# Will this change to a Trainium2 kernel pass its check?

The kernel runs 4 model parts in a row (eva02, gmlpl, whispd, pythia410) on the 8 cores of one Trainium2 chip. It is written with Tile and Bass and kept as a source tree under src/, which a build step joins into one file. The check builds it, runs it in the instruction-level simulator with the race detector on, and compares the outputs with a reference. The source before the change passes.

## The change

~~~diff
--- a/src/eva02/attention.py
+++ b/src/eva02/attention.py
@@ -8,7 +8,6 @@
 class Pipeline:
     def __init__(self, env, p, k, wave, warmers=0):
         self.env, self.nc, self.p, self.k, self.w = env, env.nc, p, k, p.w[wave]
-        self.beside = {}
         self.warmers = warmers
         self.units = [(slot, h) for slot in c.WAVES[wave] for h in range(c.HEADS)]
         self.n = len(self.units)
@@ -92,17 +91,13 @@
                 self.maximum(0)
                 self.exponential(0)
                 self.scores(1)
-                if not self.beside:
-                    warm(self.env, self.s, self.k, 6)
+                warm(self.env, self.s, self.k, 8)
             if r + 1 < self.n:
                 self.maximum(r + 1)
                 self.exponential(r + 1)
             if r + 2 < self.n:
                 self.scores(r + 2)
-            if r in self.beside:
-                self.beside[r](self.s)
-            else:
-                self.env.fill.put(self.s) or warm(self.env, self.s, self.k, self.warmers)
+            self.env.fill.put(self.s) or warm(self.env, self.s, self.k, self.warmers)
             if r < self.n:
                 self.normalize(r)
                 self.transpose(r)
--- a/src/eva02/steps.py
+++ b/src/eva02/steps.py
@@ -7,7 +7,7 @@
 from src.eva02 import ffn, front, own
 def project(env, k, p):
     pairs, a = env.arena.pairs, env.arena
-    w = p.w["a"]
+    w, wb = p.w["a"], p.w["b"]
     with Section(env, "eva_front") as s:
         warm(env, s, k, 12)
         tabs = front.Tables(env, s, p, k)
@@ -18,48 +18,31 @@
         tabs.turn(ready)
         kr = front.Rotation(env, s, p, p.raw[:], p.kk[:], slice(0, c.TOKENS), a.pair(2, front.HALF), p.turnsin[0][:])
         qa = front.Rotation(env, s, p, w.raw[:], w.q[:], slice(0, 256), a.bank(3, 256), p.turnsin[1][:, :256])
+        qb = front.Rotation(env, s, p, wb.raw[:], wb.q[:], slice(256, 640), a.bank(1, 384), p.turnsin[0][:, :384])
         qa.swap(qraw, ready)
         kr.swap(raw, ready)
+        qbraw = front.queries(env, s, p, wb, 0, raw, None)
         kr.cosine(raw, tabs.done, on_pool=True)
         qa.cosine(qraw, tabs.done)
         qa.sine()
         kr.sine()
         qa.add()
         kr.add()
+        vdone = front.values(env, s, p, tabs.copied, ready)
+        qb.swap(qbraw)
+        qb.cosine(qbraw, tabs.done)
+        qb.sine(kr.done)
+        qb.add()
         s.keep(kr.done, p.raw, p.kk)
         s.keep(qa.done, w.raw, w.q)
-        s.keep(s.now("pe"), p.ht, p.wk, p.wq, p.rot, k.ident)
-        s.keep(raw, pairs[0])
+        s.keep(qb.done, wb.raw, wb.q)
+        s.keep(s.now("pe"), p.ht, p.wk, p.wq, p.wv, p.rot, k.ident)
+        s.keep(vdone, p.v, pairs[3], pairs[4])
+        s.keep([qb.read, qbraw], pairs[0])
         s.keep([qa.read, qraw], pairs[1])
         s.keep(kr.read, pairs[2])
-        s.keep(tabs.copied, pairs[3])
-        s.keep(ready, pairs[3], pairs[4])
-        s.keep(s.now("dve"), *p.turnsin, p.cos, p.sin, p.cols.cols, p.rot, p.bq8)
-class LateProjections:
-    def __init__(self, env, p, pipe):
-        self.env, self.p, self.pipe = env, p, pipe
-        pipe.beside = {0: self.values, 3: self.queries, 4: self.rotate}
-    def values(self, s):
-        done = front.values(self.env, s, self.p, None, None)
-        self.pipe.mixed[-1], s.bank7 = done, done
-        s.keep(done, self.p.v, *self.env.arena.pairs[3:5])
-        s.keep(s.now("pe"), self.p.ht, self.p.wv)
-    def queries(self, s):
-        wb = self.p.w["b"]
-        self.raw = front.queries(self.env, s, self.p, wb, 7, s.bank7, None)
-        s.bank7 = [s.bank7, self.raw]
-        s.keep(s.now("pe"), self.p.ht, self.p.wq)
-        s.keep(self.raw, wb.raw, self.p.bq8)
-    def rotate(self, s):
-        p, wb = self.p, self.p.w["b"]
-        qb = front.Rotation(self.env, s, p, wb.raw[:], wb.q[:], slice(256, 640), self.env.arena.bank(7, 384), p.turnsin[0][:, :384])
-        qb.swap(self.raw, s.bank7)
-        qb.cosine(self.raw, None)
-        qb.sine()
-        qb.add()
-        s.bank7 = [s.bank7, qb.read]
-        s.keep(qb.done, wb.raw, wb.q, p.turnsin[0], p.cos, p.sin, self.env.arena.pairs[4])
-        s.keep(qb.swapped, p.rot)
+        s.keep(qb.done, *p.turnsin, p.cos, p.sin, p.cols.cols)
+        s.keep(vdone, p.cols.cols, p.bq8)
 def columns(env, k, *sets):
     with Section(env, "columns") as s:
         free = None
--- a/src/schedule.py
+++ b/src/schedule.py
@@ -33,7 +33,6 @@
 def program(env, k, stream, e, g, w, q):
     ea, eb, ga, gb = e.w["a"], e.w["b"], g.w["a"], g.w["b"]
     pa, pb = Pipeline(env, e, k, "a", 2), Pipeline(env, e, k, "b", 2)
-    eva.LateProjections(env, e, pa)
     e.cols2.clear(env)
     w.cols.clear(env)
     eload.first(env, e, stream)
@@ -43,10 +42,10 @@
     eva.project(env, k, e)
     Source(env, w, k, env.fill)
     eload.third(env, e, stream)
+    gload.weights(env, g, stream)
     with meet(env, "a", ea.land[:]) as m:
         eva.attend(env, pa)
         m.scatter(ea.part[:], a=16)
-    gload.weights(env, g, stream)
     eva.columns(env, k, e.cols2, w.cols)
     k.select(env)
     with meet(env, "a", ea.rows[:]) as m:
@@ -120,6 +119,7 @@
     pload.ffn_weights(env, q, stream)
     pythia.turn_keys(env, k, q, pcache.CHUNKS[:3])
     eva.columns(env, k, q.cols)
+    pcache.clear(env, q)
     with meet(env, "b", env.y0[2:5], gb.rows[:]) as m:
         eva.finish(env, k, e, "b", 1)
         m.gather(eb.out[:], TO_DRAM, a=16)
@@ -134,7 +134,6 @@
     with meet(env, "a", w.y[:]) as m:
         whisp.finish(env, k, w)
         m.gather(w.y2own[:], whisp.TO_ALL)
-    pcache.clear(env, q)
     gmlp.project_main(env, k, g, "b")
     gmlp.norm_gate(env, k, g, "b")
     pcache.tables(env, q)
~~~

## Review

The diff calls front.values(env, s, p, tabs.copied, ready), front.queries with bank 0, and Rotation.sine(kr.done). Starting from steps.py, whose project is changed: how do the unchanged lines around the hunk set ready, raw, qraw, and which pairs and sections surround them?

~~~text
$ cat -n src/eva02/steps.py | sed -n '1,80p'
1	from concourse.mybir import ActivationFunctionType as Act
2	from src.common import shared_stats
3	from src.common.rows import turn_slots
4	from src.common.section import Section, wait
5	from src.common.warm import prime, warm
6	from src.eva02 import config as c
7	from src.eva02 import ffn, front, own
8	def project(env, k, p):
9	    pairs, a = env.arena.pairs, env.arena
10	    w = p.w["a"]
11	    with Section(env, "eva_front") as s:
12	        warm(env, s, k, 12)
13	        tabs = front.Tables(env, s, p, k)
14	        normed = front.norm(env, s, p, {4: tabs.columns})
15	        tabs.expand()
16	        ready = front.turn(env, s, p, k, normed, tabs)
17	        raw, qraw = front.keys_queries(env, s, p, w, ready)
18	        tabs.turn(ready)
19	        kr = front.Rotation(env, s, p, p.raw[:], p.kk[:], slice(0, c.TOKENS), a.pair(2, front.HALF), p.turnsin[0][:])
20	        qa = front.Rotation(env, s, p, w.raw[:], w.q[:], slice(0, 256), a.bank(3, 256), p.turnsin[1][:, :256])
21	        qa.swap(qraw, ready)
22	        kr.swap(raw, ready)
23	        kr.cosine(raw, tabs.done, on_pool=True)
24	        qa.cosine(qraw, tabs.done)
25	        qa.sine()
26	        kr.sine()
27	        qa.add()
28	        kr.add()
29	        s.keep(kr.done, p.raw, p.kk)
30	        s.keep(qa.done, w.raw, w.q)
31	        s.keep(s.now("pe"), p.ht, p.wk, p.wq, p.rot, k.ident)
32	        s.keep(raw, pairs[0])
33	        s.keep([qa.read, qraw], pairs[1])
34	        s.keep(kr.read, pairs[2])
35	        s.keep(tabs.copied, pairs[3])
36	        s.keep(ready, pairs[3], pairs[4])
37	        s.keep(s.now("dve"), *p.turnsin, p.cos, p.sin, p.cols.cols, p.rot, p.bq8)
38	class LateProjections:
39	    def __init__(self, env, p, pipe):
40	        self.env, self.p, self.pipe = env, p, pipe
41	        pipe.beside = {0: self.values, 3: self.queries, 4: self.rotate}
42	    def values(self, s):
43	        done = front.values(self.env, s, self.p, None, None)
44	        self.pipe.mixed[-1], s.bank7 = done, done
45	        s.keep(done, self.p.v, *self.env.arena.pairs[3:5])
46	        s.keep(s.now("pe"), self.p.ht, self.p.wv)
47	    def queries(self, s):
48	        wb = self.p.w["b"]
49	        self.raw = front.queries(self.env, s, self.p, wb, 7, s.bank7, None)
50	        s.bank7 = [s.bank7, self.raw]
51	        s.keep(s.now("pe"), self.p.ht, self.p.wq)
52	        s.keep(self.raw, wb.raw, self.p.bq8)
53	    def rotate(self, s):
54	        p, wb = self.p, self.p.w["b"]
55	        qb = front.Rotation(self.env, s, p, wb.raw[:], wb.q[:], slice(256, 640), self.env.arena.bank(7, 384), p.turnsin[0][:, :384])
56	        qb.swap(self.raw, s.bank7)
57	        qb.cosine(self.raw, None)
58	        qb.sine()
59	        qb.add()
60	        s.bank7 = [s.bank7, qb.read]
61	        s.keep(qb.done, wb.raw, wb.q, p.turnsin[0], p.cos, p.sin, self.env.arena.pairs[4])
62	        s.keep(qb.swapped, p.rot)
63	def columns(env, k, *sets):
64	    with Section(env, "columns") as s:
65	        free = None
66	        for cols in sets:
67	            wait(env.nc.tensor, free)
68	            free = cols.turn(env, k.ident, s)
69	            s.keep(free, cols.cols, env.arena.pairs[3])
70	def pieces(env, n):
71	    if n:
72	        with Section(env, "pieces") as s:
73	            env.fill.put(s, n)
74	def attend(env, pipe, rounds=None):
75	    with Section(env, "eva_attend") as s:
76	        pipe.use(s)
77	        pipe.run(rounds) if rounds else pipe.finish()
78	def own_rows(env, k, p, wave, pair, idle=0):
79	    with Section(env, f"eva_own_{wave}") as s:
80	        warm(env, s, k, idle)
~~~

Lines 17-37 show qa and kr built by front.Rotation, with kr holding p.turnsin[0][:]; the added qb takes its first 384 columns as well. Line 16 takes ready from front.turn, and line 17 takes raw and qraw from front.keys_queries. From the front calls: what does front.py put on which engine in values, queries and Rotation, and with what waits?

~~~text
$ cat -n src/eva02/front.py | sed -n '82,161p'
82	        else:
83	            wait(nc.vector, turned[kt])
84	            ready.append(s.dve(nc.vector.tensor_scalar(out=p.ht[:, kt, :], in0=ps, scalar1=g, scalar2=b, op0=Alu.mult, op1=Alu.add)))
85	    s.keep(turned[-1], *p.x, *p.xn)
86	    s.keep(ready, p.ga)
87	    return ready
88	def keys_queries(env, s, p, w, ready):
89	    nc, a = env.nc, env.arena
90	    ps, pq = a.pair(0, HALF), a.bank(2, w.n * 128)
91	    t0 = w.slots[0] * 128
92	    for kt in range(c.KT):
93	        wait(nc.tensor, ready[:3], ready[kt])
94	        for h in range(2):
95	            mm = nc.tensor.matmul(ps[:, h, :], lhsT=p.wk[:, kt, :], rhs=p.ht[:, kt, h * HALF:(h + 1) * HALF], start=kt == 0, stop=kt == c.KT - 1)
96	        if kt == c.KT - 1:
97	            t = s.pe(mm)
98	        mm = nc.tensor.matmul(pq, lhsT=p.wq[:, kt, :], rhs=p.ht[:, kt, t0:t0 + w.n * 128], start=kt == 0, stop=kt == c.KT - 1)
99	    wait(nc.scalar, t)
100	    raw = s.act(nc.scalar.activation(out=p.raw[:].rearrange("p (h n) -> p h n", h=2), in_=ps, func=Act.Identity, bias=p.cols("b_k")))
101	    wait(nc.vector, s.pe(mm))
102	    qraw = s.dve(nc.vector.tensor_scalar(out=w.raw[:], in0=pq, scalar1=p.cols("b_q"), scalar2=0.125, op0=Alu.add, op1=Alu.mult))
103	    return raw, qraw
104	class Rotation:
105	    def __init__(self, env, s, p, src, dst, cols, ps, tmp):
106	        self.env, self.s, self.p, self.src, self.dst, self.cols, self.ps, self.tmp = env, s, p, src, dst, cols, ps, tmp
107	        self.two = len(ps.shape) == 3
108	    def view(self, t):
109	        return t.rearrange("p (h n) -> p h n", h=2) if self.two else t
110	    def swap(self, raw, free=None):
111	        nc = self.env.nc
112	        wait(nc.tensor, raw, free)
113	        if self.two:
114	            for h in range(2):
115	                mm = nc.tensor.matmul(self.ps[:, h, :], lhsT=self.p.rot[:], rhs=self.src[:, h * HALF:(h + 1) * HALF], start=True, stop=True)
116	        else:
117	            mm = nc.tensor.matmul(self.ps, lhsT=self.p.rot[:], rhs=self.src, start=True, stop=True)
118	        self.swapped = self.s.pe(mm)
119	    def cosine(self, raw, tables, on_pool=False):
120	        nc = self.env.nc
121	        engine, mark = (nc.gpsimd, self.s.pool) if on_pool else (nc.vector, self.s.dve)
122	        wait(engine, raw, tables)
123	        self.first = mark(engine.tensor_tensor(out=self.dst, in0=self.src, in1=self.p.cos[:, self.cols], op=Alu.mult))
124	    def sine(self, before=None):
125	        nc = self.env.nc
126	        wait(nc.vector, self.swapped, before)
127	        self.read = self.s.dve(nc.vector.tensor_tensor(out=self.view(self.tmp), in0=self.ps, in1=self.view(self.p.sin[:, self.cols]), op=Alu.mult))
128	    def add(self):
129	        wait(self.env.nc.vector, self.first, self.read)
130	        self.done = self.s.dve(self.env.nc.vector.tensor_tensor(out=self.dst, in0=self.dst, in1=self.tmp, op=Alu.add))
131	        return self.done
132	def queries(env, s, p, w, bank, free, ready):
133	    nc = env.nc
134	    t0, n = w.slots[0] * 128, w.n * 128
135	    ps = env.arena.bank(bank, n)
136	    wait(nc.tensor, free, ready)
137	    for kt in range(c.KT):
138	        mm = nc.tensor.matmul(ps, lhsT=p.wq[:, kt, :], rhs=p.ht[:, kt, t0:t0 + n], start=kt == 0, stop=kt == c.KT - 1)
139	    wait(nc.scalar, s.pe(mm))
140	    return s.act(nc.scalar.activation(out=w.raw[:], in_=ps, func=Act.Identity, scale=0.125, bias=p.bq8[:]))
141	def values(env, s, p, free, ready):
142	    nc, a = env.nc, env.arena
143	    wait(nc.tensor, free, ready)
144	    for i in range(c.SLOTS):
145	        ps = a.bank(6 + i // 4, 512)[:, (i % 4) * 128:(i % 4 + 1) * 128]
146	        for kt in range(c.KT):
147	            mm = nc.tensor.matmul(ps, lhsT=p.ht[:, kt, i * 128:(i + 1) * 128], rhs=p.wv[:, kt, :], start=kt == 0, stop=kt == c.KT - 1)
148	        if i == 3:
149	            t = s.pe(mm)
150	    wait(nc.scalar, t)
151	    a1 = s.act(nc.scalar.copy(p.v[:, 0:4, :].rearrange("p i e -> p (i e)"), a.bank(6)))
152	    wait(nc.scalar, s.pe(mm))
153	    return s.act(nc.scalar.copy(p.v[:, 4, :], a.bank(7, 128)))
~~~

front.py 132-153 shows queries waiting for free and ready on the tensor engine, then reading p.bq8 on scalar after a wait for the last matmul, and values writing banks 6 and 7 from p.ht and p.wv. Rotation.sine is on vector. From the bq8 read: which engine writes bq8, rot, cos and sin in Tables, and what do ready and tabs.copied cover?

~~~text
$ cat -n src/eva02/front.py | sed -n '1,80p'
1	from concourse.mybir import AluOpType as Alu
2	from concourse.mybir import ActivationFunctionType as Act
3	from src.common.norm import row_apply, row_stats
4	from src.common.section import wait
5	from src.eva02 import config as c
6	ON_ACT = (1, 3, 5)
7	HALF = c.TOKENS // 2
8	def norm(env, s, p, beside):
9	    nc, out = env.nc, []
10	    for i in range(c.SLOTS):
11	        buf = p.ln1[i]
12	        t = row_stats(env, s, buf, p.x[i][:], c.EPS)
13	        if i < c.SLOTS - 1:
14	            wait(nc.vector, buf.aggregated)
15	            u = s.dve(nc.vector.tensor_scalar(out=buf.mv[:, 0:1], in0=buf.mv[:, 0:1], scalar1=-1.0, scalar2=None, op0=Alu.mult))
16	            wait(nc.gpsimd, t, u)
17	            t = s.pool(nc.gpsimd.tensor_tensor(out=buf.mv[:, 0:1], in0=buf.mv[:, 0:1], in1=buf.mv[:, 1:2], op=Alu.mult))
18	            wait(nc.scalar, t)
19	            out.append(s.act(nc.scalar.activation(out=p.xn[i][:], in_=p.x[i][:], func=Act.Identity, scale=buf.mv[:, 1:2], bias=buf.mv[:, 0:1])))
20	            s.keep(out[-1], buf.mv)
21	        else:
22	            out.append(row_apply(env, s, buf, p.xn[i][:], p.x[i][:], t))
23	        if i in beside:
24	            beside[i]()
25	    return out
26	class Tables:
27	    def __init__(self, env, s, p, k):
28	        self.env, self.s, self.p, self.k = env, s, p, k
29	        self.rows_turned = p.cols.turn_pe(env, k.ident, s)
30	    def expand(self):
31	        nc, p, s = self.env.nc, self.p, self.s
32	        self.expanded = []
33	        for i in range(2):
34	            for two in range(2):
35	                dst = p.csx[:, i].rearrange("p s (h e two) -> p s h e two", h=c.HEADS, two=2)[:, :, :, :, two]
36	                src = p.cs[:, i].unsqueeze(2).to_broadcast([128, c.SLOTS, c.HEADS, 32])
37	                t = s.pool(nc.gpsimd.tensor_copy(dst, src))
38	            self.expanded.append(t)
39	        s.keep(t, p.cs)
40	    def turn(self, ready):
41	        nc, p, s = self.env.nc, self.p, self.s
42	        for i in range(2):
43	            ps = self.env.arena.bank16(6 + i, c.TOKENS)
44	            wait(nc.tensor, self.expanded[i], ready[6 + i])
45	            for j, tile in enumerate(c.ORDER):
46	                tr = nc.tensor.transpose(ps[:, j * 128:(j + 1) * 128], p.csx[:, i, tile, :], self.k.ident[:])
47	            u = s.pe(tr)
48	            wait(nc.vector, u)
49	            self.done = self.copied = s.dve(nc.vector.tensor_copy((p.cos, p.sin)[i][:], ps))
50	        s.keep(u, p.csx)
51	    def columns(self):
52	        nc, p, s = self.env.nc, self.p, self.s
53	        s.keep(s.dve(nc.vector.tensor_copy(p.ga[:], p.ga16[:])), p.ga16)
54	        ct = p.cols.turn_dve(self.env, s, self.rows_turned)
55	        wait(nc.vector, ct)
56	        self.bq8 = s.dve(nc.vector.tensor_scalar(out=p.bq8[:], in0=p.cols("b_q"), scalar1=0.125, scalar2=None, op0=Alu.mult))
57	        pairs = p.rot[:].rearrange("p (e two) -> p e two", two=2)
58	        ident = self.k.ident[:].rearrange("p (e two) -> p e two", two=2)
59	        nc.vector.tensor_scalar_mul(pairs[:, :, 0], ident[:, :, 1], -1.0)
60	        self.free = s.dve(nc.vector.tensor_copy(pairs[:, :, 1], ident[:, :, 0]))
61	def turn(env, s, p, k, normed, tables):
62	    nc, a = env.nc, env.arena
63	    turned = [None] * c.KT
64	    def block(kt, i):
65	        tr = nc.tensor.transpose(a.bank16(kt, c.TOKENS)[:, i * 128:(i + 1) * 128], p.xn[i][:, kt::c.KT], k.ident[:])
66	        if i == c.SLOTS - 1:
67	            turned[kt] = s.pe(tr)
68	    for i in range(c.SLOTS):
69	        wait(nc.tensor, normed[i])
70	        for kt in range(6):
71	            block(kt, i)
72	    wait(nc.tensor, tables.free)
73	    for kt in (6, 7):
74	        for i in range(c.SLOTS):
75	            block(kt, i)
76	    ready = []
77	    for kt in range(c.KT):
78	        ps, g, b = a.bank16(kt, c.TOKENS), p.ga[:, 0, kt:kt + 1], p.ga[:, 1, kt:kt + 1]
79	        if kt in ON_ACT:
80	            wait(nc.scalar, turned[kt], tables.free)
~~~

In steps.py the added values call reads p.wv, the added queries call writes wb.raw, and qb reads wb.raw and writes wb.q; the lines that place these tiles are not yet printed. From these names: where are wv, bq8, turnsin and raw placed, and where do pcache.clear, gload.weights and third lie?

~~~text
$ grep -rnE '\bwv\b|bq8|turnsin|\braw\b|def (clear|weights|third|second|first)\b|\.beside|bank7|mixed|pcache\.|gload\.|eload\.' src
src/gmlpl/steps.py:49:        mixed = spatial.mix(env, s, p, k, w, (4, 5, 6), normed, ps_done)
src/gmlpl/steps.py:50:        s.keep(mixed, pairs[2], pairs[3], w.u)
src/gmlpl/steps.py:52:            t = output.partial(env, s, p, w, slice(1, 192, 2), 96, 0, p.part3, mixed)
src/gmlpl/pieces.py:23:        wait(nc.vector, t, s.bank7)
src/gmlpl/load.py:3:def weights(env, p, stream, after=None):
src/gmlpl/spatial.py:40:    mixed = []
src/gmlpl/spatial.py:50:        mixed.append(s.dve(nc.vector.tensor_tensor(out=w.u[:, m, :], in0=ps, in1=w.u[:, m, :], op=Alu.mult)))
src/gmlpl/spatial.py:52:    return mixed
src/schedule.py:39:    eload.first(env, e, stream)
src/schedule.py:41:    eload.second(env, e, stream)
src/schedule.py:45:    eload.third(env, e, stream)
src/schedule.py:49:    gload.weights(env, g, stream)
src/schedule.py:98:    pload.keys(env, q, stream, pcache.CHUNKS[:3])
src/schedule.py:110:    pload.keys(env, q, stream, pcache.CHUNKS[3:])
src/schedule.py:121:    pythia.turn_keys(env, k, q, pcache.CHUNKS[:3])
src/schedule.py:137:    pcache.clear(env, q)
src/schedule.py:140:    pcache.tables(env, q)
src/schedule.py:141:    pythia.turn_keys(env, k, q, pcache.CHUNKS[3:])
src/common/warm.py:7:    wait(env.nc.tensor, s.bank7)
src/common/warm.py:23:            wait(self.env.nc.tensor, s.bank7)
src/common/warm.py:25:            s.bank7 = [s.bank7, t]
src/common/section.py:29:        self.lines, self.kept, self.bank7 = env.lines, {}, None
src/common/columns.py:13:    def clear(self, env):
src/pythia410/attention.py:26:def weights(env, s, p, k, banks, ready, free=None):
src/pythia410/cache.py:25:def clear(env, p):
src/eva02/front.py:56:        self.bq8 = s.dve(nc.vector.tensor_scalar(out=p.bq8[:], in0=p.cols("b_q"), scalar1=0.125, scalar2=None, op0=Alu.mult))
src/eva02/front.py:100:    raw = s.act(nc.scalar.activation(out=p.raw[:].rearrange("p (h n) -> p h n", h=2), in_=ps, func=Act.Identity, bias=p.cols("b_k")))
src/eva02/front.py:102:    qraw = s.dve(nc.vector.tensor_scalar(out=w.raw[:], in0=pq, scalar1=p.cols("b_q"), scalar2=0.125, op0=Alu.add, op1=Alu.mult))
src/eva02/front.py:103:    return raw, qraw
src/eva02/front.py:110:    def swap(self, raw, free=None):
src/eva02/front.py:112:        wait(nc.tensor, raw, free)
src/eva02/front.py:119:    def cosine(self, raw, tables, on_pool=False):
src/eva02/front.py:122:        wait(engine, raw, tables)
src/eva02/front.py:140:    return s.act(nc.scalar.activation(out=w.raw[:], in_=ps, func=Act.Identity, scale=0.125, bias=p.bq8[:]))
src/eva02/front.py:147:            mm = nc.tensor.matmul(ps, lhsT=p.ht[:, kt, i * 128:(i + 1) * 128], rhs=p.wv[:, kt, :], start=kt == 0, stop=kt == c.KT - 1)
src/eva02/plan.py:12:        self.wk, self.wq, self.wv = (t(f"e_w{n}", [128, c.KT, c.COLS]) for n in "kqv")
src/eva02/plan.py:17:        self.raw = t("e_rawk", [128, c.TOKENS])
src/eva02/plan.py:19:        self.turnsin = [t("e_turnsin0", [128, c.TOKENS])]
src/eva02/plan.py:34:        self.turnsin.append(t("e_turnsin1", [128, 384]))
src/eva02/plan.py:35:        self.bq8 = t("e_bq8", [128, 1], F32)
(73 lines in all)
~~~

front.py 43-49 shows copied set by the bank 6 and bank 7 copies on vector, which values waits for, and line 56 sets bq8 on vector before the ready writes. plan.py lines 12, 17, 19, 34 and 35 place wv, raw, turnsin and bq8. Which tiles follow them or share their bytes?

~~~text
$ cat -n src/eva02/plan.py | sed -n '1,75p'
1	from src.common.arena import F32
2	from src.common.columns import Columns
3	from src.common.norm import NormBuffers, STATS
4	from src.eva02 import config as c
5	class Plan:
6	    def __init__(self, env, k):
7	        a, s = env.arena, env.src
8	        t = a["front"].take
9	        self.x = [t(f"e_x{i}", [128, c.D]) for i in range(c.SLOTS)]
10	        self.xn = [t(f"e_xn{i}", [128, c.D]) for i in range(c.SLOTS)]
11	        self.ht = t("e_ht", [128, c.KT, c.TOKENS])
12	        self.wk, self.wq, self.wv = (t(f"e_w{n}", [128, c.KT, c.COLS]) for n in "kqv")
13	        self.cs = t("e_cs", [128, 2, c.SLOTS, 32])
14	        self.csx = t("e_csx", [128, 2, c.SLOTS, 128])
15	        self.ga16 = t("e_ga16", [128, 2, c.KT])
16	        self.ga = t("e_ga", [128, 2, c.KT], F32)
17	        self.raw = t("e_rawk", [128, c.TOKENS])
18	        self.ln1 = [NormBuffers(a["front"], f"e_ln1_{i}", 128, c.D, k.power) for i in range(c.SLOTS)]
19	        self.turnsin = [t("e_turnsin0", [128, c.TOKENS])]
20	        a["front"].rewind()
21	        self.wgu = t("e_wgu", [128, c.KT, 2, c.FF])
22	        self.wdown = t("e_wdown", [c.FFW, c.FFK, c.D])
23	        t = a["main"].take
24	        self.brow = [None, t("e_brow1", [1, c.D])]
25	        self.bgu = t("e_bgu", [1, 2, c.FF])
26	        self.silu = [t(f"e_silu{i}", [128, c.FF]) for i in range(2)]
27	        vec = [(n, s("eva02_" + n), 128) for n in ("g_m", "b_m")] + [(n, s("eva02_" + n), c.FFW) for n in ("g_hid", "b_hid")]
28	        self.cols2 = Columns(env, a["main"], "e2", 6, vec)
29	        env.main_free = a["main"].at
30	        self.brow[0] = t("e_brow0", [1, c.D])
31	        self.cos = t("e_cos", [128, c.TOKENS])
32	        self.sin = t("e_sin", [128, c.TOKENS])
33	        self.rot = t("e_rot", [128, 128])
34	        self.turnsin.append(t("e_turnsin1", [128, 384]))
35	        self.bq8 = t("e_bq8", [128, 1], F32)
36	        self.kk = t("e_kk", [128, c.TOKENS])
37	        self.v = t("e_v", [128, c.SLOTS, c.COLS])
38	        self.neg = [t(f"e_neg{i}", [128, 1], F32) for i in range(2)]
39	        self.sum = [t(f"e_sum{i}", [128, 1], F32) for i in range(2)]
40	        self.p = [t(f"e_p{i}", [128, c.TOKENS]) for i in range(2)]
41	        self.pt = [t(f"e_pt{i}", [128, c.TOKENS]) for i in range(2)]
42	        self.wo = t("e_wo", [128, c.D])
43	        self.w = {w: Wave(env, a["wave_" + w], k, w) for w in c.WAVES}
44	        self.cols = Columns(env, a["main"], "e", 6, [(n, s("eva02_" + n), 128) for n in ("b_q", "b_k", "b_v")])
45	class Wave:
46	    def __init__(self, env, zone, k, w):
47	        t, n, own = zone.take, len(c.WAVES[w]), c.own_rows(w)
48	        self.name, self.slots, self.own, self.n = w, c.WAVES[w], own, n
49	        self.land = t(f"e_land_{w}", [128, n, c.D])
50	        self.rows = t(f"e_rows_{w}", [128, n, c.D])
51	        self.ht = t(f"e_ht2_{w}", [128, c.KT, n * 128])
52	        self.part = t(f"e_part_{w}", [128, n, c.D])
53	        self.raw = t(f"e_raw_{w}", [128, n * 128])
54	        self.q = t(f"e_q_{w}", [128, n * 128])
55	        self.mixt = t(f"e_mixt_{w}", [128, n * 128])
56	        self.xo = t(f"e_xo_{w}", [own, c.D])
57	        self.x1 = t(f"e_x1_{w}", [own, c.D], F32)
58	        self.xn = t(f"e_xn2_{w}", [own, c.D])
59	        self.ln = NormBuffers(zone, f"e_ln2_{w}", own, c.D, k.power)
60	        self.hid = t(f"e_hid_{w}", [128, n, c.FF])
61	        self.hst = t(f"e_hst_{w}", [128, n, STATS], F32)
62	        self.st_rows = t(f"e_str_{w}", [n * STATS, 128], F32)
63	        self.st_all = t(f"e_sta_{w}", [n * STATS, 8, 128], F32)
64	        self.mv = t(f"e_mv_{w}", [128, n, 2], F32)
65	        self.hidt = t(f"e_hidt_{w}", [c.FFW, c.FFK, n * 128])
66	        self.out = env.arena["link"].take(f"e_out_{w}", [own, c.D])
~~~

schedule.py lines 39-49 list first, second, third and the weights load moved by the diff. In which order do loads, clears, project and columns stand in the program?

~~~text
$ cat -n src/schedule.py | sed -n '1,75p'
1	from concourse import mybir
2	from concourse.mybir import dt
3	from src.common.constants import Constants
4	from src.common.env import Env
5	from src.common.exchange import SPREAD, STATS, meet
6	from src.common.stream import Stream
7	from src.common.warm import Fill
8	from src.eva02 import config as ec
9	from src.eva02 import load as eload
10	from src.eva02 import steps as eva
11	from src.eva02.attention import Pipeline
12	from src.eva02.pieces import Pieces as EvaPieces
13	from src.eva02.plan import Plan as EvaPlan
14	from src.gmlpl import config as gc
15	from src.gmlpl import load as gload
16	from src.gmlpl import steps as gmlp
17	from src.gmlpl.pieces import Pieces as GmlpPieces
18	from src.gmlpl.plan import Plan as GmlpPlan
19	from src.pythia410 import cache as pcache
20	from src.pythia410 import config as pc
21	from src.pythia410 import load as pload
22	from src.pythia410 import steps as pythia
23	from src.pythia410.plan import Plan as PythiaPlan
24	from src.whispd import config as wc
25	from src.whispd import enter as wenter
26	from src.whispd import load as wload
27	from src.whispd import steps as whisp
28	from src.whispd.plan import Plan as WhispPlan
29	from src.whispd.source import Source
30	ZONES = (("const", 1792), ("front", 43520), ("main", 22528), ("wave_a", 33920), ("wave_b", 44288), ("side", 58496), ("link", 8192))
31	ORDERED = {mybir.EngineType.PE, mybir.EngineType.Activation, mybir.EngineType.DVE, mybir.EngineType.Pool}
32	TO_DRAM = "R (b a) d -> S b (R a) d"
33	def program(env, k, stream, e, g, w, q):
34	    ea, eb, ga, gb = e.w["a"], e.w["b"], g.w["a"], g.w["b"]
35	    pa, pb = Pipeline(env, e, k, "a", 2), Pipeline(env, e, k, "b", 2)
36	    eva.LateProjections(env, e, pa)
37	    e.cols2.clear(env)
38	    w.cols.clear(env)
39	    eload.first(env, e, stream)
40	    wload.mask(env, w)
41	    eload.second(env, e, stream)
42	    wload.source(env, w, stream)
43	    eva.project(env, k, e)
44	    Source(env, w, k, env.fill)
45	    eload.third(env, e, stream)
46	    with meet(env, "a", ea.land[:]) as m:
47	        eva.attend(env, pa)
48	        m.scatter(ea.part[:], a=16)
49	    gload.weights(env, g, stream)
50	    eva.columns(env, k, e.cols2, w.cols)
51	    k.select(env)
52	    with meet(env, "a", ea.rows[:]) as m:
53	        eva.attend(env, pb, 3)
54	        eva.own_rows(env, k, e, "a", pb)
55	        m.gather(ea.xn[:], SPREAD, a=16)
56	    wload.attention_weights(env, w, stream, after=ea.x1)
57	    with meet(env, "b", eb.land[:]) as m:
58	        eva.attend(env, pb)
59	        m.scatter(eb.part[:], a=16)
60	    with meet(env, "a", ea.st_all[:]) as m:
61	        eva.gate(env, k, e, "a")
62	        m.gather(ea.st_rows[:], STATS)
63	    wload.ffn_weights(env, w, stream, after=ea.ht)
64	    with meet(env, "b", eb.rows[:]) as m:
65	        eva.own_rows(env, k, e, "b", 2)
66	        m.gather(eb.xn[:], SPREAD, a=16)
67	    with meet(env, "a", ea.land[:]) as m:
68	        eva.down(env, k, e, "a")
69	        m.scatter(ea.part[:], a=16)
70	    eva.gate(env, k, e, "b", [0])
71	    with meet(env, "a", ga.rows[:], env.y0[0:2]) as m:
72	        eva.finish(env, k, e, "a", 2)
73	        gmlp.norm_rows(env, g, "a", ea.out)
74	        m.gather(ga.xn[:], SPREAD, a=16)
75	        m.gather(ea.out[:], TO_DRAM, a=16)
~~~

plan.py rewinds front at line 20, so wgu and wdown share front with x; main_free marks the position before brow0. schedule.py line 49 loads gmlpl weights after attend, and the diff moves that before it. From GmlpPlan: which zone holds the weights?

~~~text
$ cat -n src/gmlpl/plan.py | sed -n '1,60p'
1	from concourse import bass
2	from src.common.arena import F32
3	from src.common.columns import Columns
4	from src.common.norm import NormBuffers, STATS
5	from src.gmlpl import config as c
6	class Plan:
7	    def __init__(self, env, k):
8	        a, s = env.arena, env.src
9	        t = a["front"].take
10	        env.gmlp_weights = a["front"].at
11	        self.win = t("g_win", [128, c.KT, 2, c.CH])
12	        self.wout = t("g_wout", [128, c.CK, c.D])
13	        self.wpos = t("g_wpos", [128, c.TILES, c.TOKENS])
14	        self.wt = t("g_wt", [128, c.TILES, c.TOKENS])
15	        self.gs = t("g_gs", [128, c.CH])
16	        self.bs = t("g_bs", [128, c.CH])
17	        self.v = [t(f"g_v{i}", [128, c.CH]) for i in range(c.TILES)]
18	        t = a["link"].take
19	        self.bv = t("g_bv", [1, c.CH])
20	        self.bpos = t("g_bpos", [1, c.TOKENS])
21	        self.bout = t("g_bout", [1, c.D])
22	        me = env.rank_on(env.nc.sync)
23	        vec = [(n, s("gmlpl_" + n + "0"), 128) for n in ("g_a", "b_a")]
24	        vec += [("b_u", env.ins["gmlpl_b_in0"][bass.ds(me * c.CH, c.CH)], 128)]
25	        self.cols = Columns(env, a["link"], "g", 6, vec)
26	        for w in c.WAVES:
27	            a["wave_" + w].rewind()
28	        self.w = {w: Wave(env, a["wave_" + w], k, w) for w in c.WAVES}
29	        self.part3 = a["wave_a"].take("g_part3", [96, c.D])
30	class Wave:
31	    def __init__(self, env, zone, k, w):
32	        t, n = zone.take, len(c.WAVES[w])
33	        self.name, self.tiles, self.n = w, c.WAVES[w], n
34	        self.tokens = slice(self.tiles[0] * 128, self.tiles[-1] * 128 + 128)
35	        self.part = t(f"g_part_{w}", [128, n, c.D])
36	        self.xn = t(f"g_xn_{w}", [c.OWN, c.D])
37	        self.out = t(f"g_out_{w}", [c.OWN, c.D])
38	        self.ln = NormBuffers(zone, f"g_ln_{w}", c.OWN, c.D, k.power)
39	        self.rows = t(f"g_rows_{w}", [128, n, c.D])
40	        self.ht = t(f"g_ht_{w}", [128, c.KT, n * 128])
41	        self.land = t(f"g_land_{w}", [128, n, c.D])
42	        self.u = t(f"g_u_{w}", [128, c.CK, n * 128])
43	        self.vst = t(f"g_vst_{w}", [128, n, STATS], F32)
44	        self.st_rows = t(f"g_str_{w}", [n * STATS, 128], F32)
45	        self.st_all = t(f"g_sta_{w}", [n * STATS, 8, 128], F32)
46	        self.mv = t(f"g_mv_{w}", [128, n, 2], F32)
~~~

plan.py line 20 shows front rewound, and schedule.py line 45 runs third after project. Hazards so far: overwrite of front tiles, pair overlap, and one argument fewer in qb.swap, while qb.sine gains one and qb.cosine has tabs.done in place of None. From env.arena and the takes in plan.py: how does arena order a tile that is placed over older bytes, and what are pairs?

~~~text
$ cat -n src/common/arena.py | sed -n '1,75p'
1	from concourse import mybir
2	BF16, F32, U8 = mybir.dt.bfloat16, mybir.dt.float32, mybir.dt.uint8
3	WIDTH = {BF16: 2, F32: 4, U8: 1}
4	BASE = 16512
5	TOP = 229312
6	HOME = (0, 0, 1, 1, 2, 2, 3, 4)
7	class Zone:
8	    def __init__(self, nc, name, start, end):
9	        self.nc, self.name, self.start, self.end, self.at, self.high = nc, name, start, end, start, start
10	    def take(self, name, shape, dtype=BF16):
11	        size = WIDTH[dtype]
12	        for n in shape[1:]:
13	            size *= n
14	        size = (size + 31) // 32 * 32
15	        assert self.at + size <= self.end, f"zone {self.name}: {name} needs {size} bytes, {self.end - self.at} left"
16	        tensor = self.nc.alloc_sbuf_tensor_at(name, list(shape), dtype, offset=self.at)
17	        self.at += size
18	        self.high = max(self.high, self.at)
19	        return tensor
20	    def rewind(self, to=None):
21	        self.at = self.start if to is None else to
22	class Arena:
23	    def __init__(self, nc, zones):
24	        self.nc = nc
25	        assert nc.sbuf_base <= BASE
26	        self.slab = nc.alloc_sbuf_tensor("arena", [128, TOP - nc.sbuf_base], U8)
27	        at, self.zones = BASE, {}
28	        for name, size in zones:
29	            self.zones[name] = Zone(nc, name, at, at + size)
30	            at += size
31	        assert at <= TOP, f"zones reach {at - TOP} bytes past the end"
32	        self.pairs = [nc.alloc_psum_tensor(f"banks{i}", [128, 1 + (i < 3), 512], F32) for i in range(5)]
33	    def __getitem__(self, name):
34	        return self.zones[name]
35	    def homes(self, banks):
36	        return [self.pairs[i] for i in sorted({HOME[b] for b in banks})]
37	    def bank(self, i, n=512, rows=128):
38	        return self.pairs[HOME[i]][:rows, i % 2 if i < 6 else 0, :n]
39	    def bank16(self, i, n=1024, rows=128):
40	        return self.pairs[HOME[i]][:].bitcast(BF16)[:rows, i % 2 if i < 6 else 0, :n]
41	    def pair(self, i, n=512, rows=128):
42	        return self.pairs[i][:rows, :, :n]
~~~

GmlpPlan lines 9-17 continue front after wgu and wdown, so win to v can share bytes with ht, wq, wv and turnsin0; arena.py places fixed offsets without waits. HOME lines 6 and 38 give bank 7 its own pair 4. From s.keep in steps.py: what do keep, now and the end of a Section order?

~~~text
$ cat -n src/common/section.py | sed -n '1,80p'
1	from collections import namedtuple
2	Tick = namedtuple("Tick", "line n")
3	class Line:
4	    def __init__(self, tc, name, step=1):
5	        self.sem, self.step, self.n = tc.alloc_semaphore(name), step, 0
6	    def mark(self, inst):
7	        inst.then_inc(self.sem, self.step)
8	        self.n += self.step
9	        return Tick(self, self.n)
10	    @property
11	    def now(self):
12	        return Tick(self, self.n)
13	def flat(ticks):
14	    for t in ticks:
15	        if isinstance(t, (list, tuple)) and not isinstance(t, Tick):
16	            yield from flat(t)
17	        elif t is not None:
18	            yield t
19	def wait(engine, *ticks):
20	    top = {}
21	    for t in flat(ticks):
22	        if t.n > top.get(t.line, 0):
23	            top[t.line] = t.n
24	    for line, n in top.items():
25	        engine.wait_ge(line.sem, n)
26	class Section:
27	    def __init__(self, env, name):
28	        self.env, self.name, self.done = env, name, {}
29	        self.lines, self.kept, self.bank7 = env.lines, {}, None
30	    def __enter__(self):
31	        for line in self.lines.values():
32	            line.n = 0
33	        self.guard = self.env.tc.tile_critical(name=self.name, done=self.done)
34	        self.guard.__enter__()
35	        return self
36	    def __exit__(self, *error):
37	        if error[0] is None:
38	            for (_, line), (tensor, n) in self.kept.items():
39	                self.done.setdefault((line.sem, n), []).append(tensor[:])
40	            for line in self.lines.values():
41	                if line.n:
42	                    self.done.setdefault((line.sem, line.n), [])
43	        return self.guard.__exit__(*error)
44	    def pe(self, inst):
45	        return self.lines["pe"].mark(inst)
46	    def act(self, inst):
47	        return self.lines["act"].mark(inst)
48	    def dve(self, inst):
49	        return self.lines["dve"].mark(inst)
50	    def pool(self, inst):
51	        return self.lines["pool"].mark(inst)
52	    def now(self, name):
53	        return self.lines[name].now
54	    def keep(self, ticks, *tensors):
55	        for tick in flat([ticks]):
56	            for tensor in tensors:
57	                key = tensor.name, tick.line
58	                if tick.n > self.kept.get(key, (None, 0))[1]:
59	                    self.kept[key] = tensor, tick.n
~~~

The pcache.clear move in the diff raises a fourth hazard, a clear over bytes still read by eva.finish, gmlp or whisp. Which tiles does the pythia410 plan place, and over which rewound zones?

~~~text
$ grep -rnE 'a\["|rewind|\bt\(f?"|memset|def |Section\(|main_free|gmlp_weights' src/pythia410/plan.py
6:    def __init__(self, env, k):
8:        zone = a["wave_a"]
9:        zone.rewind()
13:        zone.rewind(env.block_diagonal)
15:        a["front"].rewind()
16:        self.vc = a["front"].take("p_vc", [128, c.B, c.COLS])
17:        self.brow = [a["front"].take(f"p_brow{i}", [1, c.D]) for i in range(2)]
18:        assert a["front"].at <= env.gmlp_weights
19:        zone = a["side"]
20:        zone.rewind()
22:        self.wqkv = t("p_wqkv", [128, c.KT, 3, c.COLS])
23:        self.wo = t("p_wo", [128, c.D])
24:        self.bqkv = t("p_bqkv", [1, 3, c.COLS])
25:        self.cs = t("p_cs", [c.B, 2, c.ROT])
26:        self.tab = t("p_tab", [c.B, 2, 4, c.ROT])
27:        self.ha = t("p_ha", [128, c.KT, c.B])
28:        self.hm = t("p_hm", [128, c.KT, c.B])
32:        zone.rewind(env.whisp_outputs)
33:        self.wup = t("p_wup", [128, c.KT, c.FF])
34:        self.wdown = t("p_wdown", [128, c.FK, c.D])
35:        self.hid = t("p_hid", [128, c.FK, c.B])
36:        zone = a["main"]
37:        zone.rewind(env.main_free)
39:        self.part = t("p_part", [c.B, c.D])
40:        self.land = t("p_land", [c.B, 1, c.D])
42:        zone.rewind(env.whisp_y[1])
43:        self.x = t("p_x", [c.B, c.D])
44:        self.xn = t("p_xn", [c.B, c.D])
46:        self.rt = t("p_rt", [c.B, 4, 4, c.ROT], F32)
47:        self.qkv = t("p_qkv", [c.B, 3, c.COLS])
48:        self.vt = t("p_vt", [128, c.B])
49:        self.neg = t("p_neg", [2 * c.B, 1], F32)
50:        self.sum = t("p_sum", [2 * c.B, 1], F32)
51:        self.p = t("p_p", [2 * c.B, c.KEYS])
52:        self.pt = t("p_pt", [128, 2 * c.B])
53:        self.pn = t("p_pn", [1, 2 * c.B])
54:        self.new = t("p_new", [128, c.B], F32)
55:        self.mixt = t("p_mixt", [128, c.B])
56:        self.yown = t("p_yown", [c.OWN, c.D])
57:        self.y = t("p_y", [c.B, c.D])
~~~

In section.py, keep records a tick for each tensor and line, and __exit__ enters it in the done dict that was passed to tile_critical. The plan grep shows wave_a rewound to env.block_diagonal, with no clear body. From that name, the clear and attend: where is block_diagonal set, what is cleared, and how does Pipeline begin mixed?

~~~text
$ grep -rnE 'block_diagonal|memset|diag|self\.mixed|eva02_|getattr|def (third|second|first|weights|clear|use)\b|e_wait|wgu\b' src
src/gmlpl/load.py:3:def weights(env, p, stream, after=None):
src/gmlpl/spatial.py:15:        diag = p.wt[:, j, j * 128:(j + 1) * 128]
src/gmlpl/spatial.py:17:        t = s.pool(nc.gpsimd.affine_select(out=diag, in_=diag, pattern=[[1, 128]], compare_op=Alu.is_ge, fill=0.0, base=0, channel_multiplier=-1))
src/main.py:8:def tile_stack_eva02_gmlpl_whispd_pythia410_kernel(tc, ins, outs):
src/NAME:1:stack_eva02_gmlpl_whispd_pythia410
src/schedule.py:169:        env.block_diagonal = env.arena["wave_a"].end - 9216
src/common/constants.py:13:        nc.gpsimd.memset(self.ident32[:], 1.0)
src/common/constants.py:16:        nc.vector.memset(self.ones[:], 1.0)
src/common/constants.py:17:        nc.vector.memset(self.power[:], -0.5)
src/common/constants.py:23:                nc.vector.memset(wide[:], 0.0)
src/common/columns.py:13:    def clear(self, env):
src/common/columns.py:14:        env.nc.vector.memset(self.rows[:], 0.0)
src/whispd/plan.py:75:        t, start = zone.take, env.block_diagonal
src/whispd/load.py:24:    nc.gpsimd.memset(p.mask[:], 0.0)
src/pythia410/plan.py:12:        assert zone.at <= env.block_diagonal
src/pythia410/plan.py:13:        zone.rewind(env.block_diagonal)
src/pythia410/attention.py:26:def weights(env, s, p, k, banks, ready, free=None):
src/pythia410/cache.py:25:def clear(env, p):
src/pythia410/cache.py:26:    env.nc.vector.memset(p.qd[:], 0.0)
src/build.py:6:module's names by string (globals(), getattr on a module), assignments to another module's names.
src/build.py:52:            if ours and (n not in self.tree.body or getattr(n, "level", 0)):
src/build.py:85:        at = f"{path_of(self.name)}:{getattr(n, 'lineno', 0)}"
src/build.py:116:            outer = [*a.defaults, *filter(None, a.kw_defaults), *getattr(n, "decorator_list", ())]
src/build.py:117:            outer += [x for x in (*(y.annotation for y in args), getattr(n, "returns", None)) if x]
src/eva02/config.py:15:    "eva02_w_q": (None, ALL8), "eva02_w_k": (None, ALL8), "eva02_w_v": (None, ALL8),
src/eva02/config.py:16:    "eva02_b_q": (ALL8,), "eva02_b_k": (ALL8,), "eva02_b_v": (ALL8,),
src/eva02/config.py:17:    "eva02_w_o": (ALL8, None),
src/eva02/config.py:18:    "eva02_w_gate": (None, ALL8), "eva02_w_up": (None, ALL8), "eva02_b_gate": (ALL8,), "eva02_b_up": (ALL8,),
src/eva02/config.py:19:    "eva02_g_hid": (ALL8,), "eva02_b_hid": (ALL8,), "eva02_w_down": (ALL8, None),
src/eva02/plan.py:21:        self.wgu = t("e_wgu", [128, c.KT, 2, c.FF])
src/eva02/plan.py:27:        vec = [(n, s("eva02_" + n), 128) for n in ("g_m", "b_m")] + [(n, s("eva02_" + n), c.FFW) for n in ("g_hid", "b_hid")]
src/eva02/plan.py:44:        self.cols = Columns(env, a["main"], "e", 6, [(n, s("eva02_" + n), 128) for n in ("b_q", "b_k", "b_v")])
src/eva02/attention.py:16:    def use(self, s):
src/eva02/attention.py:19:        self.mixed, self.freed = {}, [None, None]
src/eva02/attention.py:77:        wait(nc.tensor, self.copied.get(u), self.mixed.get(u // 2 - 1))
src/eva02/attention.py:85:            t = self.mixed[i] = self.s.act(nc.scalar.activation(out=w.mixt[:, i * 128:(i + 1) * 128], in_=mix, func=Act.Identity, bias=p.cols("b_v")))
src/eva02/attention.py:116:        wait(nc.tensor, self.mixed.get(i), free)
src/eva02/ffn.py:14:            mm = nc.tensor.matmul(ps[:, g, :], lhsT=w.ht[:, kt, i * 128:(i + 1) * 128], rhs=p.wgu[:, kt, g, :], start=False, stop=kt == c.KT - 1)
src/eva02/ffn.py:22:    s.keep(t, w.ht, p.wgu, p.bgu, k.ones)
src/eva02/load.py:5:def first(env, p, stream):
(52 lines in all)
~~~

cache.py 26 clears p.qd on vector; schedule.py 169 sets block_diagonal at the end of wave_a minus 9216, and whispd/plan.py 75 uses it too. attention.py 19 starts mixed empty. From these names and part3: who else reaches those bytes, and what whisp and gmlp steps now follow the clear?

~~~text
$ grep -rnE 'part3|^ +(whisp|gmlp)\.[a-z_]+\(env|[( ,]start( |\)|,|$)|p\.wv|p\.w\[?k|def (first|second|third)|whisp_outputs|whisp_y|\bqd\b *=|w_v"|pcache\.clear' src
src/gmlpl/plan.py:29:        self.part3 = a["wave_a"].take("g_part3", [96, c.D])
src/gmlpl/steps.py:52:            t = output.partial(env, s, p, w, slice(1, 192, 2), 96, 0, p.part3, mixed)
src/gmlpl/steps.py:53:            s.keep(t, p.part3)
src/schedule.py:73:        gmlp.norm_rows(env, g, "a", ea.out)
src/schedule.py:77:    gmlp.ahead(env, k, g)
src/schedule.py:79:        gmlp.project_in(env, k, g, "a", main=False)
src/schedule.py:83:    gmlp.project_main(env, k, g, "a")
src/schedule.py:88:        gmlp.mix(env, k, g, "a")
src/schedule.py:89:        m.scatter(g.part3[:], whisp.TO_OWNERS, a=wc.OWN)
src/schedule.py:90:        gmlp.partials(env, k, g, "a")
src/schedule.py:93:        whisp.enter_rows(env, k, w, g.bout, 0)
src/schedule.py:97:    gmlp.finish(env, k, g, "a", ea.out, 1)
src/schedule.py:100:        whisp.self_attend(env, k, w)
src/schedule.py:103:    gmlp.store(env, ga)
src/schedule.py:107:        whisp.cross_attend(env, k, w)
src/schedule.py:116:        whisp.join(env, k, w)
src/schedule.py:126:        gmlp.norm_rows(env, g, "b", eb.out)
src/schedule.py:129:        whisp.feed_forward(env, k, w)
src/schedule.py:132:        gmlp.project_in(env, k, g, "b", main=False)
src/schedule.py:135:        whisp.finish(env, k, w)
src/schedule.py:137:    pcache.clear(env, q)
src/schedule.py:138:    gmlp.project_main(env, k, g, "b")
src/schedule.py:139:    gmlp.norm_gate(env, k, g, "b")
src/schedule.py:151:    whisp.store(env, w)
src/schedule.py:156:        gmlp.finish(env, k, g, "b", eb.out, 1)
src/schedule.py:158:    gmlp.store(env, gb)
src/common/arena.py:8:    def __init__(self, nc, name, start, end):
src/common/arena.py:9:        self.nc, self.name, self.start, self.end, self.at, self.high = nc, name, start, end, start, start
src/whispd/plan.py:27:        at = env.whisp_outputs = a["side"].at
src/whispd/plan.py:56:        env.whisp_y = at, zone.at
src/whispd/plan.py:64:        self.v = t("w_v", [c.T, c.COLS])
src/whispd/plan.py:75:        t, start = zone.take, env.block_diagonal
src/whispd/plan.py:76:        zone.rewind(start)
src/whispd/plan.py:78:        zone.rewind(start)
src/whispd/plan.py:80:        zone.rewind(start)
src/whispd/plan.py:83:        zone.rewind(start)
src/pythia410/config.py:16:    "pythia410_w_q": (None, ALL8), "pythia410_w_k": (None, ALL8), "pythia410_w_v": (None, ALL8),
src/pythia410/plan.py:14:        self.qd = zone.take("p_qd", [128, c.B, 2 * c.B])
src/pythia410/plan.py:32:        zone.rewind(env.whisp_outputs)
src/pythia410/plan.py:41:        assert zone.at <= env.whisp_y[0]
(50 lines in all)
~~~

The last result showed whispd/plan.py rewinding to block_diagonal four times, and feed_forward and finish at schedule.py 129 and 135 after the new clear. It did not show which tiles lie there, nor the load that fills p.wv. Both hazards stay open. Does the changed kernel pass with those two risks weighed?

## Verdict

1. The change moves values, queries and rotation of wave b into project, the gmlpl weight load before attend, and pcache.clear before finish b. LateProjections had ordered bank 7 through bank7, and had set mixed[-1] to the tick of values (steps.py 44).
2. Banks: queries in bank 0 waits for raw, the scalar read of pair 0 (front.py 100, 136). Bank 1 follows on the tensor engine. values waits for copied and ready (front.py 49, 143). HOME puts banks 6 and 7 in pairs 3 and 4, both kept to vdone. Closed.
3. turnsin0: qb.sine waits for kr.done, which follows kr.add. bq8 is written at front.py 56 before the vector ready writes at 84, which keys_queries awaits. Closed.
4. gmlpl weights continue front after wgu and wdown (plan.py 20-22, gmlpl/plan.py 9-17), so they may overlay ht, wq, wv and turnsin0. project now keeps these to the last tensor tick and qb.done; the pool cosine precedes kr.done. The ticks are sound, though the load code was not read.
5. Open: the load that fills wv was not seen; a load in third would come too late.
6. Weighs most, open: p.qd starts at block_diagonal (pythia410/plan.py 13-14), where whispd/plan.py 75-83 also places tiles. feed_forward and finish now follow the clear. If they write there, qd is spoiled; likely they do not, but unproved. The extra fill pieces are unread too. The kernel likely passes.

Forecast: passes.

## The check

~~~text
tile_stack_eva02_gmlpl_whispd_pythia410.py: 50 modules, 2448 lines
Relative error of output 0 in the simulator: 5.331e-03
Relative error of output 1 in the simulator: 6.437e-03
Relative error of output 2 in the simulator: 7.844e-03
Relative error of output 3 in the simulator: 8.276e-03
1 passed
~~~

## What the pass rests on

The changed kernel passed with relative errors from 5.331e-03 to 8.276e-03, but the p.qd and p.wv hazards were not explained by that. From front.py 43-49 and 141-147, does the run still pass when values no longer waits for the vector copies of banks 6 and 7?

In project, tabs.turn writes its cosine and sine transposes to banks 6 and 7, and vector copies them to p.cos and p.sin (front.py 43-49). values then overwrites banks 6 and 7 on the tensor engine. tabs.copied makes it wait for both copies. Between tabs.turn and values the tensor engine's waits name qraw, ready and raw, none of them the tick of a copy; qb.swap, which waits for the wave b raw, comes after values. Without tabs.copied, the matmuls of values should race with the vector reads.

~~~diff
--- a/src/eva02/steps.py
+++ b/src/eva02/steps.py
@@ -28,7 +28,7 @@
         kr.sine()
         qa.add()
         kr.add()
-        vdone = front.values(env, s, p, tabs.copied, ready)
+        vdone = front.values(env, s, p, None, ready)
         qb.swap(qbraw)
         qb.cosine(qbraw, tabs.done)
         qb.sine(kr.done)
~~~

Data race: the race detector likely stops the run with RaceCondition on pair 3 or 4 (banks3 or banks4), between a matmul of values on the tensor engine and the vector copy in tabs.turn.

~~~text
tile_stack_eva02_gmlpl_whispd_pythia410.py: 50 modules, 2448 lines
E   concourse.bass_interp.WorkerRaceCondition: Worker process crashed during simulation: 1 (exit code 1), 2 (exit code 1), 3 (exit code 1), 4 (exit code 1), 5 (exit code 1), 6 (exit code 1), 7 (exit code 1), 8 (exit code 1)
E   Worker 1 raised bass_rust.PsumBankConflict: PSUM bank conflict (core 0): PE WRITE(banks3) and the earlier DVE READ(banks3) both use PSUM bank 6, partitions 0-31, and nothing orders them: the earlier instruction is DVE instruction #41 and engine PE is only synchronized with DVE instructions through #40. Two engines may not access one 2048-byte PSUM bank within the same 32-partition quadrant at the same time, reads included and whether or not their bytes overlap (here partitions 0-127 on DVE and 0-127 on PE): the bank is one single-ported RAM per partition and the hardware does not arbitrate. On trn2 the NEFF runs to completion and NRT reports TRAINIUM_NC_ERROR_TYPE_PSUM_COLLISION (NRT_EXEC_COMPLETED_WITH_ERR, code 1004), a colliding read can return corrupted data and a colliding Activation or DVE write is mostly dropped; measured for every pairing of a PE write, an Activation read or write and a DVE read or write in one block, clean across quadrants and across banks. Order the two with a semaphore wait, or put them on different banks. (neuron-cc's scheduler fences such pairs, in a
E   Prior Instruction I-650 : DVE TensorCopy wait:S[line_pe]>=13 out=[dt.bfloat16@timed_kernel/e_cos_155_set:[[640, 128], [1, 640]]] in=[dt.bfloat16@banks3_set:[[1024, 128], [1, 640]]]  update:S[line_dve]++1 layer=timed_kernel
E   Current Instruction I-694 :  PE Matmult wait:S[load_5]>=16 out=[dt.float32@banks3_set:[[512, 128], [1, 128]]] in=[dt.bfloat16@timed_kernel/e_wv_129_set:[[1024, 128], [1, 128]], dt.bfloat16@timed_kernel/e_ht_126_set:[[5120, 128], [1, 128]]] start_tensor_calc=True stop_tensor_calc=False tile_size=(128, 128) tile_position=(0, 0)  layer=timed_kernel
E   Prior READ AP: PhysicalAccessPattern(ap=[[1024, 128], [1, 640]], offset=0, dtype=dt.bfloat16, dynamic_ap_info=None, memref='banks3', memsetref='banks3_set', shape_register=None, bass_ap=None)
E   Current WRITE AP: PhysicalAccessPattern(ap=[[512, 128], [1, 128]], offset=0, dtype=dt.float32, dynamic_ap_info=None, memref='banks3', memsetref='banks3_set', shape_register=None, bass_ap=None)
E   Prior Instruction Traceback:
E     File "test_sim_stack_eva02_gmlpl_whispd_pythia410.py", line 1161, in test_tile_stack_eva02_gmlpl_whispd_pythia410
E       _rtest()
E     File "test_sim_stack_eva02_gmlpl_whispd_pythia410.py", line 867, in test_tile_stack_eva02_gmlpl_whispd_pythia410
E       _ret = tile_stack_eva02_gmlpl_whispd_pythia410_kernel(tc, ins, outs)
E     File "src/main.py:9, in tile_stack_eva02_gmlpl_whispd_pythia410_kernel
E       schedule__run(tc, ins, outs)
E     File "src/schedule.py:171, in schedule__run
E       schedule__program(env, k, stream, e, g, w, q)
E     File "src/schedule.py:42, in schedule__program
E       eva02_steps__project(env, k, e)
E     File "src/eva02/steps.py:18, in eva02_steps__project
E       tabs.turn(ready)
E     File "src/eva02/front.py:49, in turn
E       self.done = self.copied = s.dve(nc.vector.tensor_copy((p.cos, p.sin)[i][:], ps))
E   Current Instruction Traceback:
E     File "test_sim_stack_eva02_gmlpl_whispd_pythia410.py", line 1161, in test_tile_stack_eva02_gmlpl_whispd_pythia410
E       _rtest()
E     File "test_sim_stack_eva02_gmlpl_whispd_pythia410.py", line 867, in test_tile_stack_eva02_gmlpl_whispd_pythia410
E       _ret = tile_stack_eva02_gmlpl_whispd_pythia410_kernel(tc, ins, outs)
E     File "src/main.py:9, in tile_stack_eva02_gmlpl_whispd_pythia410_kernel
E       schedule__run(tc, ins, outs)
E     File "src/schedule.py:171, in schedule__run
E       schedule__program(env, k, stream, e, g, w, q)
E     File "src/schedule.py:42, in schedule__program
E       eva02_steps__project(env, k, e)
E     File "src/eva02/steps.py:31, in eva02_steps__project
E       vdone = eva02_front__values(env, s, p, None, ready)
E     File "src/eva02/front.py:147, in eva02_front__values
E       mm = nc.tensor.matmul(ps, lhsT=p.ht[:, kt, i * 128:(i + 1) * 128], rhs=p.wv[:, kt, :], start=kt == 0, stop=kt == eva02_config__KT - 1)
E   (The other workers' errors are in this exception's `raised`, and on stderr.)
1 failed
~~~

## Why

In src/eva02/steps.py, project passes tabs.copied to front.values, so the tensor engine waits before its matmuls overwrite bank 6 (banks3), from which vector copies the cosine transposes into p.cos. The changed kernel passed. With None in its place the run stopped on PsumBankConflict: PE WRITE(banks3) against the earlier DVE READ(banks3), the copy being DVE instruction #41 and PE synchronized only through #40. The runs isolate this wait; they do not isolate bank 7, the moved gmlpl load or the earlier clear of p.qd.

In these versions, the overwrite of bank 6 by values held where tabs.copied was awaited in values (the changed kernel) or kept on pairs[3] by project (the source before), and failed in the try that had neither.

Read before the verdict: src/eva02/steps.py:1-80, src/eva02/front.py:82-161, src/eva02/front.py:1-80, src/eva02/plan.py:1-75, src/schedule.py:1-75, src/gmlpl/plan.py:1-60, src/common/arena.py:1-75, src/common/section.py:1-80.
